# Will this change to a Trainium2 kernel pass its check?

The kernel runs 3 model parts in a row (beit, dsv2, gptneo) on the 8 cores of one Trainium2 chip. It is written with Tile and Bass and kept as a source tree under src/, which a build step joins into one file. The check builds it, runs it in the instruction-level simulator with the race detector on, and compares the outputs with a reference. The source before the change passes.

## The change

~~~diff
--- a/src/beit/attention.py
+++ b/src/beit/attention.py
@@ -6,7 +6,7 @@
 from src.common.softmax import attend
 ACT = mybir.ActivationFunctionType
 SCORES = (0, 1, 2, 6)
-def run(nc, arena, c, t, s, at):
+def run(nc, arena, c, t, s, at, more):
     bv = first_column("beit_b_v")
     own = (slice(0, 64), slice(64, 128))
     for n in (NUMBER["beit.hank0"], NUMBER["beit.hank1"]):
@@ -22,6 +22,8 @@
         q = slice(i * 128, (i + 1) * 128)
         if i == 0:
             nc.tensor.wait_ge(s.act, of_v[1])
+        if i == 3:
+            more()
         for r in range(4):
             for h in range(2):
                 mm = nc.tensor.matmul(arena.banks[4][own[h], q], t.v[:, r, own[h]], t.pt[:, h, r, q], start=r == 0, stop=r == 3)
--- a/src/beit/stages.py
+++ b/src/beit/stages.py
@@ -49,29 +49,30 @@
     with tc.tile_critical(name="beit_in", done=done):
         sp = k.load(done, "beit.wo", "beit.wo")
         sp = stream.own(nc, s, done, dsv2_loads.own_tiles(k.d, k.ins, k.on_sp), k.d.wkvo, sp)
-        k.load(done, "beit.bor", "dsv2.wqr", sp)
+        k.load(done, "beit.bor", "dsv2.wg0", sp)
         warm(nc, arena, c, 5, 12)
         at = norm_in.run(nc, arena, c, t, s)
         done.update({(s.dve, at[2] - 1): [c.cols_a[:]], (s.dve, at[2]): [c.cols_b[:]]})
         at = qkv.run(nc, arena, c, t, s, at)
-        at = mix.run(nc, arena, c, t, s, at)
-        settle(done, s, at, [t.x, t.h, t.hT, t.stats, t.aggr, t.small, t.wq, t.wk, t.wv, t.qT, t.kT, t.v, t.p, t.pt, t.mixT, t.hank,
+        at = mix.run(nc, arena, c, t, s, at, lambda: routing.gates(nc, arena, c, k.d, s))
+        settle(done, s, at, [k.d.grow, t.x, t.h, t.hT, t.stats, t.aggr, t.small, t.wq, t.wk, t.wv, t.qT, t.kT, t.v, t.p, t.pt, t.mixT, t.hank,
                              t.gb, c.eye, c.flip, c.ones, c.first, c.rows_a, c.rows_b, c.eps6, *arena.banks])
 def feed_forward(k):
     nc, tc, arena, c, s, t = k.nc, k.tc, k.arena, k.c, k.s, k.b
     land = [t.mixr, *mlp.landing(t), t.yall0, t.yall1, t.yall2, t.yall3, *dsv2.landing(k), k.d.rall, k.d.wkv]
     with tc.collective(replica_groups=EVERY, shared_outs=[x[:] for x in land], sems=15) as cc:
         scatter(cc, 0, t.mixr[:], t.mixT[:], "R p (S c) -> S p R c")
-        dsv2.route(k)
+        dsv2.count(k)
         own_rows(k)
         vectors(k)
         dsv2.columns(k)
+        dsv2.rank(k)
         dsv2.fold_query(k)
         done = {}
         with tc.tile_critical(name="beit_out", done=done):
             stream.behind(nc, t.mixr[:])
             k.load(done, "beit.wup", "beit.wdn")
-            warm(nc, arena, c, 6, 10)
+            warm(nc, arena, c, 6, 3)
             at = out_proj.project(nc, arena, c, t, s)
             warm(nc, arena, c, 6, 12)
             at = out_proj.norm(nc, arena, c, t, s, at)
@@ -88,7 +89,7 @@
         with tc.tile_critical(name="beit_mlp", done=done):
             nc.scalar.preload_act_table_set("gelu_apprx_tanh_and_others")
             stream.behind(nc, t.hall0[:])
-            k.load(done, "dsv2.sg1", "dsv2.wg2")
+            k.load(done, "dsv2.wg1", "dsv2.wg1")
             warm(nc, arena, c, 6, 1)
             at = mlp.up(nc, arena, c, t, s)
             done[(s.pe, at[0])] = [t.wup[:], *[x[:] for x in mlp.landing(t)]]
--- a/src/common/order.py
+++ b/src/common/order.py
@@ -1,10 +1,10 @@
 ORDER = (
     "beit.x0", "beit.x1", "beit.x2", "beit.x3", "beit.wq", "beit.wk", "beit.wv", "beit.hank0", "beit.hank1",
-    "beit.wo", "beit.bor", "beit.lsr", "dsv2.cos", "dsv2.sin", "dsv2.grow", "dsv2.lift", "dsv2.wqr",
+    "beit.wo", "beit.bor", "beit.lsr", "dsv2.cos", "dsv2.sin", "dsv2.grow", "dsv2.lift", "dsv2.wqr", "dsv2.sg1", "dsv2.wg0",
     "beit.wup", "beit.wdn",
-    "dsv2.sg1", "dsv2.wg2",
+    "dsv2.wg1",
     "gptneo.k0", "gptneo.k1", "dsv2.wo", "dsv2.su1",
-    "dsv2.wu1", "dsv2.wg1", "dsv2.wg0", "dsv2.wu0", "dsv2.wu4", "dsv2.wd0", "dsv2.wd1", "dsv2.wd2", "dsv2.wd3",
+    "dsv2.wu0", "dsv2.wu1", "dsv2.wg2", "dsv2.wu2", "dsv2.wd0", "dsv2.wd1", "dsv2.wd2", "dsv2.wd3",
     "gptneo.wq", "gptneo.wk", "gptneo.wv",
     "gptneo.v0", "gptneo.v1", "gptneo.wo",
 )
--- a/src/dsv2/config.py
+++ b/src/dsv2/config.py
@@ -1,6 +1,6 @@
 SCALE = 0.093819419
 HID_TILES = [128] * 6 + [112]
 TILES = 5, 4, 3, 0, 1, 2
-SPLIT = {"g": (("0", 0, 256), ("2", 256, 384), ("1", 384, 704)), "u": (("0", 0, 128), ("4", 128, 384), ("1", 384, 704))}
+SPLIT = {"g": (0, 3, 9, 16), "u": (0, 6, 11, 16)}
 PARTS = slice(0, 256), slice(256, 384)
 
--- a/src/dsv2/experts.py
+++ b/src/dsv2/experts.py
@@ -6,7 +6,7 @@
 ACT = mybir.ActivationFunctionType
 BANKS = {5: (0, 1), 4: (2, 3), 3: (4, 5), 0: (0, 1), 1: (2, 3), 2: (4, 5)}
 TURNED, SPREAD = 6, 7
-NEEDS = {5: ("wg1", "wu1"), 0: ("wg0", "wu0"), 1: ("wu4",), 2: ("wg2",)}
+NEEDS = {0: ("wg0", "wu0"), 3: ("wg1",), 6: ("wu1",), 9: ("wg2",), 11: ("wu2",)}
 def landed(t):
     return t.x0, t.x1, t.x2, t.x3
 def piece(t, a, m):
@@ -42,14 +42,15 @@
         inv_root(nc, self.s, self.h.at["act"], t.rstc[:], out, self.c.eps6[:], 1.0 / 2048)
         self.h.at["act"] += 2
         self.of["root",] = self.s.act, self.h.at["act"]
-    def rows(self, a, m, bank, on_act, free=()):
-        nc, t, tp = self.nc, self.t, self.arena.bank16(bank)
-        x, root = piece(t, a, m), t.rstc[:, a:a + 1]
+    def turn_rows(self, a, m, bank, *free):
+        nc, tp, x = self.nc, self.arena.bank16(bank), piece(self.t, a, m)
         self.wait(nc.tensor, *free)
         for r in range(8):
             last = nc.tensor.transpose(tp[:, r * 128:r * 128 + 128], x[:, r, :], self.c.eye[:])
         self.mark("pe", last, "turned", a, m)
-        dst, src = t.xr[:, a, :, m, :], tp.rearrange("p (r f) -> p r f", r=8)
+    def rows(self, a, m, bank, on_act):
+        nc, t, root = self.nc, self.t, self.t.rstc[:, a:a + 1]
+        dst, src = t.xr[:, a, :, m, :], self.arena.bank16(bank).rearrange("p (r f) -> p r f", r=8)
         engine = nc.scalar if on_act else nc.vector
         self.wait(engine, ("turned", a, m), ("root",))
         if on_act:
@@ -94,7 +95,6 @@
     def products(self, j, n):
         nc, i = self.nc, TILES.index(j)
         if n == 0:
-            arrived(nc.tensor, self.s, *("dsv2." + name for name in NEEDS.get(j, ())))
             self.wait(nc.tensor, *((("hs", x) for x in TILES[:i] if BANKS[x] == BANKS[j]) if i > 2 else [("xs", 14), ("xs", 15)]))
         for k in range(16):
             mm = self.product(j, n, k)
@@ -133,21 +133,25 @@
         for m in range(2):
             for a in range(2):
                 self.shared(a, m)
+        units = list(zip(range(4, 8), ((0, 0), (1, 0), (0, 1), (1, 1))))
+        for bank, (a, m) in units:
+            self.turn_rows(a, m, bank)
         self.roots()
         nc.scalar.preload_act_table_set("silu_and_others")
-        for bank, (a, m) in enumerate(((0, 0), (1, 0), (0, 1), (1, 1))):
-            self.rows(a, m, 4 + bank, bank == 1)
+        for bank, (a, m) in units:
+            self.rows(a, m, bank, bank == 5)
         for a in range(2):
             self.product_shared(a)
         for m in range(2):
-            self.rows(2, m, 4 + m, m == 1, [("xr", m, 0)])
+            self.turn_rows(2, m, 4 + m, ("xr", m, 0))
+            self.rows(2, m, 4 + m, m == 1)
             self.shared(2, m)
-        arrived(nc.tensor, s, *("dsv2." + name for name in NEEDS[5]))
         for k in range(4):
             self.selected(k)
         self.product_shared(2)
         for k in range(16):
             self.wait(nc.tensor, ("xs", k))
+            arrived(nc.tensor, s, *("dsv2." + name for name in NEEDS.get(k, ())))
             if k == 0:
                 self.wait(nc.tensor, *(("hids", a) for a in range(3)), ("root",))
             for j in TILES[0:2]:
--- a/src/dsv2/loads.py
+++ b/src/dsv2/loads.py
@@ -8,8 +8,8 @@
            "dsv2.wo": (t.wo[:], tiles(ins["dsv2_w_o"][:, :]), t.wo)}
     for w, name, a, b in ((t.wg, "g", "dsv2_w_gate", "dsv2_w_sg"), (t.wu, "u", "dsv2_w_up", "dsv2_w_su")):
         expert = tiles(ins[a][0, :, :])
-        for part, first, last in SPLIT[name]:
-            out[f"dsv2.w{name}{part}"] = (w[:, :, first:last], expert[:, :, first:last], w)
+        for part, (first, last) in enumerate(zip(SPLIT[name], SPLIT[name][1:])):
+            out[f"dsv2.w{name}{part}"] = (w[:, first:last, 0:704], expert[:, first:last, :], w)
         out[f"dsv2.s{name}1"] = (w[:, :, 704:880], tiles(ins[b][:, :]), w)
     down, shared = ins["dsv2_w_down"], ins["dsv2_w_sd"]
     out["dsv2.wd0"] = (t.wd[:, 0:5, :], tiles(down[0, 0:640, :]), t.wd)
--- a/src/dsv2/plan.py
+++ b/src/dsv2/plan.py
@@ -25,7 +25,7 @@
     "dsv2.st": ("const", 6528, [128, 384], BF16),
     "dsv2.sel": ("const", 4736, [128, 3, 128], BF16),
     "dsv2.lane": ("up", 0, [128, 1], F32),
-    "dsv2.most": ("up", 32, [128, 1], F32),
+    "dsv2.most": ("up", 32, [128, 4], F32),
     "dsv2.count": ("up", 64, [128, 1], I32),
     "dsv2.some": ("up", 6144, [128, 384], F32),
     "dsv2.rank": ("up", 7680, [128, 384], F32),
--- a/src/dsv2/routing.py
+++ b/src/dsv2/routing.py
@@ -5,23 +5,27 @@
 LEAST = 32
 def constants(nc, t):
     nc.gpsimd.iota(t.lane[:], [[0, 1]], base=1, channel_multiplier=1, allow_small_or_imprecise_dtypes=True)
-def rank(nc, arena, c, t, s):
-    gates = arena.bank(1, 384)
+def gates(nc, arena, c, t, s):
     landed(nc.tensor, s, "dsv2.grow")
-    nc.tensor.matmul(gates, c.ones[0:1, :], t.grow[:], start=True, stop=True).then_inc(s.pe, 1)
-    nc.vector.wait_ge(s.pe, 1)
-    nc.vector.tensor_scalar(t.some[:], gates, 0.0, None, ALU.not_equal).then_inc(s.dve, 1)
-    nc.vector.wait_ge(s.dve, 1)
+    nc.tensor.matmul(arena.bank(1, 384), c.ones[0:1, :], t.grow[:], start=True, stop=True)
+def count(nc, arena, t, s):
+    for a in range(3):
+        tokens = slice(a * 128, a * 128 + 128)
+        nc.vector.tensor_scalar(t.some[:, tokens], arena.bank(1, 384)[:, tokens], 0.0, None, ALU.not_equal, ALU.add,
+                                accum_out=t.most[:, a:a + 1]).then_inc(s.dve, 1)
+    nc.vector.wait_ge(s.dve, 3)
+    nc.vector.tensor_reduce(t.most[:, 3:4], t.most[:, 0:3], mybir.AxisListType.X, ALU.max).then_inc(s.dve, 1)
+    nc.vector.wait_ge(s.dve, 4)
+    nc.vector.tensor_scalar(t.count[:], t.most[:, 3:4], float(LEAST), None, ALU.max).then_inc(s.dve, 1)
+    return 0, 0, 5, 0
+def rank(nc, arena, t, s):
     for a in range(3):
         tile = t.some[:, a * 128:a * 128 + 128]
         nc.vector.tensor_tensor_scan(t.rank[:, a * 128:a * 128 + 128], tile, tile, 0.0, ALU.add, ALU.max).then_inc(s.dve, 1)
-    nc.vector.wait_ge(s.dve, 4)
-    nc.vector.tensor_reduce(t.most[:], t.rank[:, 127:384:128], mybir.AxisListType.X, ALU.max).then_inc(s.dve, 1)
-    nc.vector.wait_ge(s.dve, 5)
-    nc.vector.tensor_scalar(t.count[:], t.most[:], float(LEAST), None, ALU.max).then_inc(s.dve, 1)
+    nc.vector.tensor_copy(t.gates[:], arena.bank(1, 384)).then_inc(s.dve, 1)
+    nc.vector.wait_ge(s.dve, 3)
     nc.vector.scalar_tensor_tensor(t.st[:], t.rank[:], t.lane[:], t.some[:], ALU.is_equal, ALU.mult).then_inc(s.dve, 1)
-    nc.vector.tensor_copy(t.gates[:], gates).then_inc(s.dve, 1)
-    return 1, 0, 8, 0
+    return 0, 0, 5, 0
 def columns(nc, t, s):
     n = nc.tensor.value_load(t.count[0:1, 0:1], min_val=LEAST, max_val=128)
     one, three = nc.tensor.shape_register(0), nc.tensor.shape_register(1)
--- a/src/dsv2/start.py
+++ b/src/dsv2/start.py
@@ -16,11 +16,16 @@
     with k.tc.tile_critical(name="dsv2_fold_q", done=done):
         at = weights.fold_query(k.nc, k.c, t, s)
         settle(done, s, at, [t.half, t.wqr, t.wqc, k.c.cols_b])
-def route(k):
+def count(k):
     s, t, done = k.s, k.d, {}
-    with k.tc.tile_critical(name="dsv2_route", done=done):
-        at = routing.rank(k.nc, k.arena, k.c, t, s)
-        settle(done, s, at, [t.grow, t.some, t.rank, t.most, t.lane, t.count, t.gates, t.st, k.c.ones, k.arena.banks[1]])
+    with k.tc.tile_critical(name="dsv2_count", done=done):
+        at = routing.count(k.nc, k.arena, t, s)
+        settle(done, s, at, [t.some, t.most, t.count, k.arena.banks[1]])
+def rank(k):
+    s, t, done = k.s, k.d, {}
+    with k.tc.tile_critical(name="dsv2_rank", done=done):
+        at = routing.rank(k.nc, k.arena, t, s)
+        settle(done, s, at, [t.some, t.rank, t.lane, t.gates, t.st, k.arena.banks[1]])
 def columns(k):
     s, done = k.s, {}
     with k.tc.tile_critical(name="dsv2_columns", done=done):
~~~

## Review

The change moves the gate matmul into the attention mix, splits the routing into count and rank, and re-slices the expert weights by row. This call asks which files src/ holds.

~~~text
$ wc -l src/*
     1 src/NAME
    39 src/beit/attention.py
     3 src/beit/config.py
    55 src/beit/finish.py
    17 src/beit/loads.py
    48 src/beit/mlp.py
    72 src/beit/norm_in.py
    90 src/beit/out_proj.py
    59 src/beit/plan.py
    46 src/beit/qkv.py
   122 src/beit/stages.py
   206 src/build.py
    36 src/common/arena.py
    65 src/common/consts.py
    13 src/common/counts.py
     8 src/common/exchange.py
     6 src/common/norms.py
    11 src/common/order.py
    16 src/common/pe.py
    12 src/common/sems.py
    84 src/common/softmax.py
    23 src/common/stream.py
     3 src/common/warm.py
    28 src/dsv2/attention.py
     5 src/dsv2/config.py
    46 src/dsv2/down.py
   192 src/dsv2/experts.py
    24 src/dsv2/finish.py
    45 src/dsv2/latents.py
    23 src/dsv2/lift.py
    25 src/dsv2/loads.py
    68 src/dsv2/out_proj.py
   103 src/dsv2/plan.py
    29 src/dsv2/query.py
    37 src/dsv2/routing.py
   125 src/dsv2/stages.py
    36 src/dsv2/start.py
    64 src/dsv2/weights.py
    42 src/gptneo/attention.py
     1 src/gptneo/config.py
    10 src/gptneo/loads.py
    28 src/gptneo/norm.py
    33 src/gptneo/out_proj.py
    30 src/gptneo/plan.py
    31 src/gptneo/qkv.py
    85 src/gptneo/stages.py
    13 src/gptneo/weights.py
     6 src/main.py
    52 src/schedule.py
    12 src/shards.py
  2228 total
~~~

The listing gave 50 files, with src/beit/stages.py at 122 lines. This call asks in which order the critical sections stand in src/beit/stages.py and which tiles each one settles.

~~~text
$ cat -n src/beit/stages.py | sed -n '1,80p'
1	from src.beit import attention as mix
2	from src.beit import finish, loads, mlp, norm_in, out_proj, qkv
3	from src.common import consts, stream
4	from src.common.exchange import EVERY, gather, scatter
5	from src.common.sems import settle
6	from src.common.warm import warm
7	from src.dsv2 import loads as dsv2_loads
8	from src.dsv2 import routing
9	from src.dsv2 import start as dsv2
10	def flat(x):
11	    return x[:].rearrange("p r k c -> p r (k c)")
12	def start(k):
13	    nc, c, s, t, d = k.nc, k.c, k.s, k.b, k.d
14	    nc.scalar.preload_act_table_set("natural_log_exp_and_others")
15	    done = {}
16	    with k.tc.tile_critical(name="loads_in", done=done):
17	        consts.load_first(nc, c, s, k.ins)
18	        k.load(done, "beit.x0", "beit.hank1")
19	        consts.load_columns(nc, c, s, k.ins)
20	        k.on_sp = nc.sync.partition_id()
21	        nc.sync.nop().then_inc(s.sp, 1)
22	        nc.scalar.nop().then_inc(s.act, 1)
23	        done.update({(s.sp, 10): [c.rows_a[:], c.rows_b[:]], (s.act, 1): [c.first[:]]})
24	    with k.tc.tile_critical(name="pid_dve", done={(s.dve, 1): []}):
25	        k.on_dve = nc.vector.partition_id()
26	        nc.vector.nop().then_inc(s.dve, 1)
27	    consts.build(nc, c)
28	    routing.constants(nc, d)
29	    done = {}
30	    with k.tc.tile_critical(name="own", done=done):
31	        out_proj.choose(nc, c, t, s, k.on_dve)
32	        dsv2.choose(k)
33	        done.update({(s.dve, 2): [t.sel[:], c.eye[:]], (s.dve, 4): [d.mine[:]]})
34	def vectors(k):
35	    arena, c, s, t, done = k.arena, k.c, k.s, k.b, {}
36	    with k.tc.tile_critical(name="beit_vec", done=done):
37	        at = out_proj.vectors(k.nc, arena, c, t, s)
38	        settle(done, s, at, [t.lsa, t.lsr, t.bls, c.cols_a, c.ones, arena.banks[3]])
39	def own_rows(k):
40	    nc, s, t, done = k.nc, k.s, k.b, {}
41	    with k.tc.tile_critical(name="beit_own", done=done):
42	        out_proj.own_rows(nc, k.arena, t).then_inc(s.pe, 1)
43	        k.pid = nc.gpsimd.partition_id()
44	        nc.gpsimd.nop().then_inc(s.pool, 1)
45	        done.update({(s.pe, 1): [t.sel[:], t.x[:], k.arena.banks[5][:]], (s.pool, 1): []})
46	def attention(k):
47	    nc, tc, arena, c, s, t = k.nc, k.tc, k.arena, k.c, k.s, k.b
48	    done = {}
49	    with tc.tile_critical(name="beit_in", done=done):
50	        sp = k.load(done, "beit.wo", "beit.wo")
51	        sp = stream.own(nc, s, done, dsv2_loads.own_tiles(k.d, k.ins, k.on_sp), k.d.wkvo, sp)
52	        k.load(done, "beit.bor", "dsv2.wqr", sp)
53	        warm(nc, arena, c, 5, 12)
54	        at = norm_in.run(nc, arena, c, t, s)
55	        done.update({(s.dve, at[2] - 1): [c.cols_a[:]], (s.dve, at[2]): [c.cols_b[:]]})
56	        at = qkv.run(nc, arena, c, t, s, at)
57	        at = mix.run(nc, arena, c, t, s, at)
58	        settle(done, s, at, [t.x, t.h, t.hT, t.stats, t.aggr, t.small, t.wq, t.wk, t.wv, t.qT, t.kT, t.v, t.p, t.pt, t.mixT, t.hank,
59	                             t.gb, c.eye, c.flip, c.ones, c.first, c.rows_a, c.rows_b, c.eps6, *arena.banks])
60	def feed_forward(k):
61	    nc, tc, arena, c, s, t = k.nc, k.tc, k.arena, k.c, k.s, k.b
62	    land = [t.mixr, *mlp.landing(t), t.yall0, t.yall1, t.yall2, t.yall3, *dsv2.landing(k), k.d.rall, k.d.wkv]
63	    with tc.collective(replica_groups=EVERY, shared_outs=[x[:] for x in land], sems=15) as cc:
64	        scatter(cc, 0, t.mixr[:], t.mixT[:], "R p (S c) -> S p R c")
65	        dsv2.route(k)
66	        own_rows(k)
67	        vectors(k)
68	        dsv2.columns(k)
69	        dsv2.fold_query(k)
70	        done = {}
71	        with tc.tile_critical(name="beit_out", done=done):
72	            stream.behind(nc, t.mixr[:])
73	            k.load(done, "beit.wup", "beit.wdn")
74	            warm(nc, arena, c, 6, 10)
75	            at = out_proj.project(nc, arena, c, t, s)
76	            warm(nc, arena, c, 6, 12)
77	            at = out_proj.norm(nc, arena, c, t, s, at)
78	            done.update({(s.act, at[1] - 1): [t.hs0[:]], (s.dve, at[2] - 1): [t.hs1[:]], (s.act, at[1]): [t.hs2[:]], (s.dve, at[2]): [t.hs3[:]]})
79	            at = out_proj.turn_residual(nc, arena, c, t, s, at)
80	            settle(done, s, at, [t.mixr, t.wo, t.lsa, t.bor, t.x1, t.stats, t.aggr, t.small, t.hn, t.x1bT, t.bls, c.eye, c.eye32, c.halves, c.ones,
~~~

This call asks what src/beit/attention.py does on bank 1 and on the PE around the i == 3 block where the new call more() stands.

~~~text
$ cat -n src/beit/attention.py | sed -n '1,39p'
1	from concourse import mybir
2	from src.beit.qkv import values
3	from src.common.consts import first_column
4	from src.common.order import NUMBER
5	from src.common.sems import RING
6	from src.common.softmax import attend
7	ACT = mybir.ActivationFunctionType
8	SCORES = (0, 1, 2, 6)
9	def run(nc, arena, c, t, s, at):
10	    bv = first_column("beit_b_v")
11	    own = (slice(0, 64), slice(64, 128))
12	    for n in (NUMBER["beit.hank0"], NUMBER["beit.hank1"]):
13	        nc.tensor.wait_ge(s.ring[n % RING], 16 * (n // RING + 1))
14	    def scores(tiles):
15	        for n in tiles:
16	            lo = 384 - 128 * (n // 2)
17	            nc.tensor.matmul(arena.bank(SCORES[n % 4]), c.flip[:], t.hank[:, n % 2, lo:lo + 512], start=True, stop=False)
18	        for n in tiles:
19	            q = slice(n // 2 * 128, n // 2 * 128 + 128)
20	            nc.tensor.matmul(arena.bank(SCORES[n % 4]), t.qT[own[n % 2], q], t.kT[own[n % 2], :], start=False, stop=True).then_inc(s.pe, 1)
21	    def mix(i):
22	        q = slice(i * 128, (i + 1) * 128)
23	        if i == 0:
24	            nc.tensor.wait_ge(s.act, of_v[1])
25	        for r in range(4):
26	            for h in range(2):
27	                mm = nc.tensor.matmul(arena.banks[4][own[h], q], t.v[:, r, own[h]], t.pt[:, h, r, q], start=r == 0, stop=r == 3)
28	        mm.then_inc(s.pe, 1)
29	    def leave(i):
30	        q = slice(i * 128, (i + 1) * 128)
31	        nc.scalar.activation(t.mixT[:, q], arena.bank(4)[:, q], ACT.Identity, bias=c.cols_a[:, bv:bv + 1], scale=1.0).then_inc(s.act, 1)
32	    of_v = []
33	    nc.tensor.wait_ge(s.dve, at[2])
34	    nc.tensor.wait_ge(s.act, at[1])
35	    at, left = attend(nc, arena, c, s, at, [512] * 8, SCORES, 2, scores, t.p, t.small[:, 8:40], (3, 7),
36	                      lambda n: t.pt[:, n % 2, :, n // 2 * 128:n // 2 * 128 + 128], (0, 2, 4, 6),
37	                      {0: (5, (0, 1)), 1: (6, (2, 3)), 2: (7, (4, 5)), 3: (8, (6, 7))}, mix, leave,
38	                      (5, 6), lambda n, pe, act: values(nc, arena, t, s, n, pe, act, of_v))
39	    return at
~~~

The file src/beit/attention.py uses banks 0, 1, 2 and 6 for scores (line 8), so bank 1 is shared with more(). This call asks how attend orders the last scores in bank 1, their readers and mix(3).

~~~text
$ cat -n src/common/softmax.py | sed -n '1,80p'
1	from concourse import mybir
2	from src.common.pe import turn
3	from src.common.warm import warm
4	ALU = mybir.AluOpType
5	ACT = mybir.ActivationFunctionType
6	AX = mybir.AxisListType
7	def attend(nc, arena, c, s, at, widths, ring, group, scores, p, m, turned, dst, on_act, after, mix, leave, idle=None, fill=None):
8	    pe, act, dve, pool = at
9	    count, ahead = len(widths), len(ring) // group
10	    of_scores, of_exp, evac, left, due = {}, {}, {}, {}, []
11	    def form(g):
12	        tiles = range(g * group, min((g + 1) * group, count))
13	        scores(tiles)
14	        for i, n in enumerate(tiles):
15	            of_scores[n] = pe + i + 1
16	        return len(tiles)
17	    for g in range(ahead):
18	        pe += form(g)
19	    for n in range(-1, count + 1):
20	        if n + 1 < count:
21	            sb, pn, k = arena.bank(ring[(n + 1) % len(ring)], widths[n + 1]), p[:, (n + 1) % 3, 0:widths[n + 1]], 4 * n + 4
22	            nc.vector.wait_ge(s.pe, of_scores[n + 1])
23	            nc.vector.tensor_reduce(m[:, k:k + 1], sb, AX.X, ALU.max, negate=True).then_inc(s.dve, 1)
24	            dve += 1
25	            nc.scalar.wait_ge(s.dve, dve)
26	            nc.scalar.activation(pn, sb, ACT.Exp, bias=m[:, k:k + 1], scale=1.0, accum_out=m[:, k + 1:k + 2]).then_inc(s.act, 1)
27	            act += 1
28	            of_exp[n + 1] = act
29	        if 0 <= n < count:
30	            pn, k, w = p[:, n % 3, 0:widths[n]], 4 * n, widths[n]
31	            nc.vector.wait_ge(s.act, of_exp[n])
32	            nc.vector.reciprocal(m[:, k + 2:k + 3], m[:, k + 1:k + 2]).then_inc(s.dve, 1)
33	            nc.vector.wait_ge(s.dve, dve + 1)
34	            nc.vector.tensor_scalar(pn, pn, m[:, k + 2:k + 3], None, ALU.mult).then_inc(s.dve, 1)
35	            dve += 2
36	            nc.tensor.wait_ge(s.dve, dve)
37	            if n >= 2:
38	                nc.tensor.wait_ge(*evac[n - 2])
39	            tp = arena.bank16(turned[n % 2])
40	            turn(nc, tp, (pn[:, r * 128:(r + 1) * 128] for r in range(w // 128)), c.eye).then_inc(s.pe, 1)
41	            pe += 1
42	            of_turn = pe
43	            if (n + 1) % group == 0 and n + 1 + (ahead - 1) * group < count:
44	                pe += form((n + 1) // group + ahead - 1)
45	            if fill is not None:
46	                pe, act = fill(n, pe, act)
47	            if idle is not None and n >= idle[1]:
48	                warm(nc, arena, c, idle[0], 1)
49	        for h, ready in due:
50	            nc.scalar.wait_ge(s.pe, ready)
51	            leave(h)
52	            act += 1
53	            left[h] = act
54	        due = []
55	        if n >= 1:
56	            w = widths[n - 1]
57	            src = arena.bank16(turned[(n - 1) % 2])[:, 0:w].rearrange("p (r t) -> p r t", t=128)
58	            if n - 1 in on_act:
59	                nc.scalar.wait_ge(s.pe, before_turn)
60	                nc.scalar.copy(dst(n - 1), src).then_inc(s.act, 1)
61	                act += 1
62	                evac[n - 1] = (s.act, act)
63	            else:
64	                nc.vector.wait_ge(s.pe, before_turn)
65	                nc.vector.tensor_copy(dst(n - 1), src).then_inc(s.dve, 1)
66	                dve += 1
67	                evac[n - 1] = (s.dve, dve)
68	        if n >= 0:
69	            before_turn = of_turn
70	        for h, (last, tiles) in after.items():
71	            if n == last:
72	                for i in tiles:
73	                    nc.tensor.wait_ge(*evac[i])
74	                if h - 1 in left:
75	                    nc.tensor.wait_ge(s.act, left[h - 1])
76	                mix(h)
77	                pe += 1
78	                due.append((h, pe))
79	    for h, ready in due:
80	        nc.scalar.wait_ge(s.pe, ready)
~~~

In src/common/softmax.py lines 15 to 26 each score tile is read by a DVE reduction and an ACT exponential. This call asks what issue, landed and own in src/common/stream.py record and wait on.

~~~text
$ cat -n src/common/stream.py | sed -n '1,23p'
1	from src.common.order import NUMBER, ORDER
2	from src.common.sems import RING
3	def issue(nc, s, loads, done, first, last, at=0):
4	    numbers = range(NUMBER[first], NUMBER[last] + 1)
5	    for i, n in enumerate(numbers):
6	        dst, src, tensor = loads[ORDER[n]]
7	        if n >= RING:
8	            nc.sync.wait_ge(s.ring[n % RING], 16 * (n // RING))
9	        nc.sync.dma_start(dst, src).then_inc(s.ring[n % RING], 16)
10	        nc.sync.nop().then_inc(s.sp, 1)
11	        done[(s.sp, at + i + 1)] = [tensor[:]]
12	    return at + len(numbers)
13	def landed(engine, s, *names):
14	    for name in names:
15	        engine.wait_ge(s.ring[NUMBER[name] % RING], 16 * (NUMBER[name] // RING + 1))
16	def behind(nc, x):
17	    nc.sync.keepalive_nop([nc.sync.lower_ap(x)])
18	def own(nc, s, done, pairs, tensor, at):
19	    for dst, src in pairs:
20	        nc.sync.dma_start(dst, src).then_inc(s.own, 16)
21	    nc.sync.nop().then_inc(s.sp, 1)
22	    done[(s.sp, at + 1)] = [tensor[:]]
23	    return at + 1
~~~

This call asks at which region, offset and shape src/dsv2/plan.py places some, most, count, rank, grow, gates, wg and wu.

~~~text
$ cat -n src/dsv2/plan.py | sed -n '1,80p'
1	from src.common.arena import BF16, F32, I32
2	TABLE = {
3	    "dsv2.wqr": ("raw", 0, [128, 16, 384], BF16),
4	    "dsv2.wkv": ("raw", 12288, [128, 8, 576], BF16),
5	    "dsv2.wkvo": ("raw", 21504, [128, 2, 576], BF16),
6	    "dsv2.wkvs": ("raw", 23808, [128, 576], BF16),
7	    "dsv2.wqc": ("attn", 0, [128, 8, 512], BF16),
8	    "dsv2.lift": ("attn", 17408, [128, 4, 512], BF16),
9	    "dsv2.wo": ("attn", 21504, [128, 16, 256], BF16),
10	    "dsv2.wg": ("gate", 0, [128, 16, 880], BF16),
11	    "dsv2.wu": ("up", 0, [128, 16, 880], BF16),
12	    "dsv2.wd": ("down", 0, [128, 7, 2048], BF16),
13	    "dsv2.half": ("act", 2048, [128, 3, 384], F32),
14	    "dsv2.halfo": ("act", 2048, [128, 576], F32),
15	    "dsv2.gown": ("const", 9984, [128, 2], F32),
16	    "dsv2.mine": ("const", 10016, [128, 4], F32),
17	    "dsv2.qtab": ("const", 3200, [128, 384], F32),
18	    "dsv2.cs": ("const", 4736, [128, 3, 128], BF16),
19	    "dsv2.kcs": ("const", 5504, [64, 128], BF16),
20	    "dsv2.cst": ("const", 7296, [128, 2, 96], BF16),
21	    "dsv2.tab": ("const", 7680, [128, 384], BF16),
22	    "dsv2.town": ("const", 8448, [128, 64], BF16),
23	    "dsv2.grow": ("const", 8960, [1, 384], BF16),
24	    "dsv2.gates": ("const", 5760, [128, 384], BF16),
25	    "dsv2.st": ("const", 6528, [128, 384], BF16),
26	    "dsv2.sel": ("const", 4736, [128, 3, 128], BF16),
27	    "dsv2.lane": ("up", 0, [128, 1], F32),
28	    "dsv2.most": ("up", 32, [128, 1], F32),
29	    "dsv2.count": ("up", 64, [128, 1], I32),
30	    "dsv2.some": ("up", 6144, [128, 384], F32),
31	    "dsv2.rank": ("up", 7680, [128, 384], F32),
32	    "dsv2.lsrc": ("const", 7296, [128, 5, 64], BF16),
33	    "dsv2.latn": ("const", 7936, [64, 512], BF16),
34	    "dsv2.krot": ("const", 8960, [64, 2, 64], BF16),
35	    "dsv2.ktmp": ("const", 9216, [64, 2, 64], F32),
36	    "dsv2.small": ("const", 9728, [128, 64], F32),
37	    "dsv2.hT0": ("attn", 8192, [128, 8, 2, 64], BF16),
38	    "dsv2.hT1": ("attn", 10240, [128, 8, 2, 64], BF16),
39	    "dsv2.hT2": ("attn", 12288, [128, 8, 2, 64], BF16),
40	    "dsv2.hT3": ("attn", 14336, [128, 8, 2, 64], BF16),
41	    "dsv2.rall": ("act", 0, [1, 8, 64], F32),
42	    "dsv2.rq": ("act", 2048, [128, 384], F32),
43	    "dsv2.lat": ("early", 8192, [128, 8, 5, 64], BF16),
44	    "dsv2.mix0": ("early", 13312, [128, 8, 256], BF16),
45	    "dsv2.mix1": ("early", 17408, [128, 8, 128], BF16),
46	    "dsv2.mix2": ("early", 19456, [128, 8, 256], BF16),
47	    "dsv2.mix3": ("early", 23552, [128, 8, 128], BF16),
48	    "dsv2.resid": ("early", 25600, [128, 6, 2, 64], BF16),
49	    "dsv2.qn": ("early", 27648, [128, 2, 384], BF16),
50	    "dsv2.qr": ("early", 29184, [128, 2, 384], BF16),
51	    "dsv2.kn": ("early", 30720, [128, 2, 384], BF16),
52	    "dsv2.v": ("early", 32256, [128, 3, 256], BF16),
53	    "dsv2.pt": ("early", 33792, [128, 2, 3, 384], BF16),
54	    "dsv2.p": ("early", 38400, [128, 3, 384], BF16),
55	    "dsv2.latv": ("act", 2048, [128, 4, 384], BF16),
56	    "dsv2.mixs0": ("act", 5120, [128, 256], BF16),
57	    "dsv2.mixs1": ("act", 5632, [128, 128], BF16),
58	    "dsv2.mixs2": ("act", 5888, [128, 256], BF16),
59	    "dsv2.mixs3": ("act", 6400, [128, 128], BF16),
60	    "dsv2.x2T": ("raw", 24576, [128, 2, 384], F32),
61	    "dsv2.residg": ("act", 6656, [128, 2, 384], BF16),
62	    "dsv2.xgs0": ("early", 35328, [128, 256], BF16),
63	    "dsv2.xgs1": ("early", 35840, [128, 256], BF16),
64	    "dsv2.xgs2": ("early", 36352, [128, 128], BF16),
65	    "dsv2.xgs3": ("early", 36608, [128, 128], BF16),
66	    "dsv2.sq": ("early", 36864, [128, 2, 384], BF16),
67	    "dsv2.ssrow": ("early", 38400, [1, 384], F32),
68	    "dsv2.x2n": ("act", 5376, [128, 3, 256], F32),
69	    "dsv2.x0": ("raw", 8192, [128, 8, 256], BF16),
70	    "dsv2.x1": ("raw", 12288, [128, 8, 256], BF16),
71	    "dsv2.x2": ("act", 0, [128, 8, 128], BF16),
72	    "dsv2.x3": ("act", 2048, [128, 8, 128], BF16),
73	    "dsv2.xr": ("early", 0, [128, 3, 8, 2, 128], BF16),
74	    "dsv2.xs": ("early", 13312, [128, 16, 3, 128], BF16),
75	    "dsv2.ssall": ("early", 40960, [8, 384], F32),
76	    "dsv2.rstc": ("early", 27648, [128, 3], F32),
77	    "dsv2.sils": ("early", 27712, [128, 3, 176], BF16),
78	    "dsv2.hids": ("early", 28768, [128, 3, 176], BF16),
79	    "dsv2.sil": ("early", 29824, [128, 2, 384], BF16),
80	    "dsv2.hs": ("early", 31360, [128, 2, 384], BF16),
~~~

This call asks how the waits in src/dsv2/experts.py are made and which banks its turned and spread rows use.

~~~text
$ cat -n src/dsv2/experts.py | sed -n '1,80p'
1	from concourse import mybir
2	from src.common.norms import inv_root
3	from src.common.stream import landed as arrived
4	from src.dsv2.config import PARTS, TILES
5	ALU = mybir.AluOpType
6	ACT = mybir.ActivationFunctionType
7	BANKS = {5: (0, 1), 4: (2, 3), 3: (4, 5), 0: (0, 1), 1: (2, 3), 2: (4, 5)}
8	TURNED, SPREAD = 6, 7
9	NEEDS = {5: ("wg1", "wu1"), 0: ("wg0", "wu0"), 1: ("wu4",), 2: ("wg2",)}
10	def landed(t):
11	    return t.x0, t.x1, t.x2, t.x3
12	def piece(t, a, m):
13	    part = a // 2
14	    at = a * 128 - PARTS[part].start
15	    return landed(t)[2 * part + m][:, :, at:at + 128]
16	class Experts:
17	    def __init__(self, nc, arena, c, t, s, h, shapes):
18	        self.nc, self.arena, self.c, self.t, self.s, self.h = nc, arena, c, t, s, h
19	        self.one, self.three = shapes
20	        self.of = {}
21	    def mark(self, engine, inst, *key):
22	        self.of[key] = self.h.mark(engine, inst)
23	    def wait(self, engine, *keys):
24	        for key in keys:
25	            if key in self.of:
26	                engine.wait_ge(*self.of[key])
27	    def shared(self, a, m):
28	        nc, t = self.nc, self.t
29	        x = piece(t, a, m)
30	        for r in range(8):
31	            for n, w in enumerate((t.wg, t.wu)):
32	                mm = nc.tensor.matmul(self.arena.banks[a][:, n * 176:n * 176 + 176], x[:, r, :], w[:, 2 * r + m, 704:880],
33	                                      start=r == m == n == 0, stop=r == 7 and m == n == 1)
34	        if m:
35	            self.mark("pe", mm, "shared", a)
36	    def roots(self):
37	        nc, t, out = self.nc, self.t, self.arena.bank(3, 3)
38	        for a in range(3):
39	            mm = nc.tensor.matmul(out[:, a:a + 1], t.ssall[:, a * 128:a * 128 + 128], self.c.ones32[0:8, 0:1], start=True, stop=True)
40	        self.mark("pe", mm, "ss")
41	        self.wait(nc.scalar, ("ss",))
42	        inv_root(nc, self.s, self.h.at["act"], t.rstc[:], out, self.c.eps6[:], 1.0 / 2048)
43	        self.h.at["act"] += 2
44	        self.of["root",] = self.s.act, self.h.at["act"]
45	    def rows(self, a, m, bank, on_act, free=()):
46	        nc, t, tp = self.nc, self.t, self.arena.bank16(bank)
47	        x, root = piece(t, a, m), t.rstc[:, a:a + 1]
48	        self.wait(nc.tensor, *free)
49	        for r in range(8):
50	            last = nc.tensor.transpose(tp[:, r * 128:r * 128 + 128], x[:, r, :], self.c.eye[:])
51	        self.mark("pe", last, "turned", a, m)
52	        dst, src = t.xr[:, a, :, m, :], tp.rearrange("p (r f) -> p r f", r=8)
53	        engine = nc.scalar if on_act else nc.vector
54	        self.wait(engine, ("turned", a, m), ("root",))
55	        if on_act:
56	            self.mark("act", nc.scalar.activation(dst, src, ACT.Copy, scale=root), "xr", a, m)
57	        else:
58	            self.mark("dve", nc.vector.tensor_scalar(dst, src, root, None, ALU.mult), "xr", a, m)
59	    def product_shared(self, a):
60	        nc, t, bank, root = self.nc, self.t, self.arena.banks[a], self.t.rstc[:, a:a + 1]
61	        self.wait(nc.scalar, ("shared", a), ("root",))
62	        self.mark("act", nc.scalar.activation(t.sils[:, a, :], bank[:, 0:176], ACT.Silu, scale=root), "sils", a)
63	        self.wait(nc.vector, ("sils", a))
64	        self.mark("dve", nc.vector.scalar_tensor_tensor(t.hids[:, a, :], bank[:, 176:352], root, t.sils[:, a, :], ALU.mult, ALU.mult), "hids", a)
65	    def turn_shared(self):
66	        nc, t, tp = self.nc, self.t, self.arena.bank16(SPREAD)
67	        self.wait(nc.tensor, *(("hids", a) for a in range(3)), ("xs", 15))
68	        for a in range(3):
69	            nc.tensor.transpose(tp[64:128, 512 + a * 128:640 + a * 128], t.hids[:, a, 0:64], self.c.eye[:])
70	        for a in range(3):
71	            last = nc.tensor.transpose(tp[0:112, a * 128:a * 128 + 128], t.hids[:, a, 64:176], self.c.eye[:])
72	        self.mark("pe", last, "turned shared")
73	        self.wait(nc.vector, ("turned shared",))
74	        self.mark("dve", nc.vector.tensor_copy(t.hid[64:128, 5, :], tp[64:128, 512:896]), "five")
75	        self.mark("dve", nc.vector.tensor_copy(t.hid6[0:112, :], tp[0:112, 0:384]), "spread")
76	    def selected(self, k):
77	        nc, t, bank = self.nc, self.t, self.arena.banks[4 + k % 4]
78	        self.wait(nc.tensor, *((("xr", a, m) for a in range(3) for m in range(2)) if k == 0 else [("xs", k - 4)]))
79	        for a in range(3):
80	            mm = nc.tensor.matmul(bank[:, a * 128:a * 128 + 128].shape_from_register(self.one), t.xr[:, a, k // 2, k % 2, :],
~~~

This call asks in which order the critical sections of src/dsv2/stages.py run, and which tensors the expert section settles.

~~~text
$ cat -n src/dsv2/stages.py | sed -n '1,80p'
1	from contextlib import contextmanager
2	from src.beit import stages as beit
3	from src.common import stream
4	from src.common.counts import Counts, finish
5	from src.common.exchange import EVERY, gather, scatter
6	from src.common.sems import settle
7	from src.common.warm import warm
8	from src.dsv2 import attention as mix
9	from src.dsv2.start import landing
10	from src.dsv2.config import PARTS
11	from src.dsv2 import down as out_sums, experts as hidden, finish as total, latents, lift, out_proj, query
12	from src.gptneo import stages as gptneo
13	def attention(k):
14	    nc, tc, arena, c, s, t = k.nc, k.tc, k.arena, k.c, k.s, k.d
15	    with tc.collective(replica_groups=EVERY, shared_outs=[x[:] for x in (t.lat, t.mix0, t.mix1, t.mix2, t.mix3)], sems=5) as cc:
16	        done = {}
17	        with tc.tile_critical(name="dsv2_entry", done=done):
18	            nc.sync.wait_ge(s.pe, 5)
19	            k.load(done, "gptneo.k0", "dsv2.su1")
20	            warm(nc, arena, c, 1, 3)
21	            at = latents.norm(nc, arena, c, t, s)
22	            query.piece(nc, arena, t, 0)
23	            query.piece(nc, arena, t, 1)
24	            at = latents.turn(nc, arena, c, t, s, at)
25	            done[(s.dve, at[2])] = [t.lsrc[:], arena.banks[0][:], arena.banks[7][:]]
26	            query.piece(nc, arena, t, 2)
27	            at = query.roots(nc, arena, c, t, s, at)
28	            done[(s.dve, at[2])] = [arena.banks[3][:]]
29	            at = query.last_piece(nc, arena, t, s, at)
30	            settle(done, s, at, [t.wqc, t.latn, t.ktmp, t.krot, t.kcs, t.small, *landing(k), t.rall, t.rq, t.qn, t.qr, t.qtab,
31	                                 c.eye, c.ones, c.ones32, c.cols_b, c.eps6, *[arena.banks[i] for i in (1, 2, 4, 5)]])
32	        gather(cc, 4, beit.flat(t.lat), t.lsrc[:].rearrange("p k c -> p (k c)"))
33	        beit.rows(k)
34	        done = {}
35	        with tc.tile_critical(name="dsv2_mix", done=done):
36	            warm(nc, arena, c, 1, 4)
37	            at = lift.run(nc, arena, c, t, s)
38	            at, left = mix.run(nc, arena, c, t, s, at)
39	            for n, x in enumerate(mix.sent(t)):
40	                finish(done, (s.act, left[n]), x)
41	            settle(done, s, at, [t.lat, t.latv, t.lift, t.kn, t.v, t.qn, t.qr, t.p, t.pt, t.small,
42	                                 c.eye, c.ones, c.mask, *arena.banks])
43	        for n, (dst, src) in enumerate(zip((t.mix0, t.mix1, t.mix2, t.mix3), mix.sent(t))):
44	            gather(cc, n, dst[:], src[:])
45	        for h in range(2):
46	            gptneo.keys(k, h)
47	def experts(k):
48	    nc, tc, arena, c, s, t = k.nc, k.tc, k.arena, k.c, k.s, k.d
49	    with tc.collective(replica_groups=EVERY, shared_outs=[x[:] for x in (*hidden.landed(t), t.ssall)], sems=5) as cc:
50	        done = {}
51	        with tc.tile_critical(name="dsv2_out", done=done):
52	            warm(nc, arena, c, 5, 3)
53	            at = out_proj.run(nc, arena, c, t, s)
54	            done.update({(s.dve, 6): [t.xgs0[:]], (s.dve, 7): [t.xgs1[:]], (s.dve, 9): [t.xgs2[:]], (s.dve, 10): [t.xgs3[:]], (s.dve, 11): [t.x2T[:]]})
55	            settle(done, s, at, [t.wo, t.mix0, t.mix1, t.mix2, t.mix3, *landing(k), t.mine, t.resid, t.residg, c.cols_b, c.ones, c.eye,
56	                                 *[arena.banks[i] for i in (0, 1, 4, 5)]])
57	        for n, (dst, src) in enumerate(zip(hidden.landed(t), out_proj.sent(t))):
58	            gather(cc, n, dst[:], src[:])
59	        done = {}
60	        with tc.tile_critical(name="dsv2_ss", done=done):
61	            at = out_proj.squares(nc, arena, c, t, s)
62	            done[(s.dve, 2)] = [t.x2T[:]]
63	            settle(done, s, at, [t.sq, t.ssrow, c.ones, c.eye, arena.banks[2], arena.banks[3]])
64	        gather(cc, 4, t.ssall[:], t.ssrow[:], "R p c -> S (R p) c")
65	    done = {}
66	    with tc.tile_critical(name="dsv2_x2rows", done=done):
67	        at = total.residual_rows(nc, arena, c, t, s)
68	        settle(done, s, at, [t.x2T, t.x2n, c.eye32, arena.banks[5], arena.banks[6]])
69	    done, h = {}, Counts(s)
70	    k.tile = out_sums.Rows(nc, arena, t, s, None, 0)
71	    with tc.tile_critical(name="dsv2_up", done=done):
72	        stream.behind(nc, t.x0[:])
73	        k.load(done, "dsv2.wu1", "gptneo.wv")
74	        warm(nc, arena, c, 7, 3)
75	        of_products = hidden.Experts(nc, arena, c, t, s, h, k.slots).run(k.tile.fill)
76	        finish(done, of_products, t.wg, t.wu, t.xs)
77	        settle(done, s, h.last(), [*hidden.landed(t), t.xr, t.xs, t.ssall, t.rstc, t.gates, t.st, t.sel, t.sils, t.hids, t.sil, t.hs, t.hT, t.hid, t.hid6,
78	                                   t.wd, c.ones, c.eye, c.ones32, c.eps6, *arena.banks])
79	@contextmanager
80	def sums(k):
~~~

This call asks how src/common/sems.py defines RING, and what settle does with the counts that a section returns, given that count and rank now return 0, 0, 5, 0.

~~~text
$ cat -n src/common/sems.py | sed -n '1,12p'
1	RING = 24
2	class Sems:
3	    def __init__(self, tc):
4	        self.pe, self.act, self.dve, self.pool, self.sp = (tc.alloc_semaphore(n) for n in ("pe", "act", "dve", "pool", "sp"))
5	        self.own = tc.alloc_semaphore("own")
6	        self.first = tc.alloc_semaphore("first")
7	        self.cols_a, self.cols_b = tc.alloc_semaphore("cols_a"), tc.alloc_semaphore("cols_b")
8	        self.ring = [tc.alloc_semaphore(f"ring{i}") for i in range(RING)]
9	def settle(done, s, at, tensors):
10	    for sem, value in zip((s.pe, s.act, s.dve, s.pool), at):
11	        if value:
12	            done.setdefault((sem, value), []).extend(x[:] for x in tensors)
~~~

The load calls seen so far name x0 to hank1, wo, bor to wqr, wup to wdn, k0 to su1 and wu1 to gptneo.wv; in the new ORDER wu0 lies between su1 and wu1. This call asks whether any other load call exists.

~~~text
$ grep -rnE 'k\.load\(|\.issue\(|stream\.issue|stream\.own|SPLIT|"wu|wu0|dma_start\(' src
src/gptneo/stages.py:85:    k.nc.scalar.dma_start(k.outs[2][:, :].flatten().rearrange("(b p f) -> p b f", b=2, p=128), t.o[:])
src/schedule.py:24:        return stream.issue(self.nc, self.s, self.loads, done, first, last, at)
src/schedule.py:28:                self.nc.sync.dma_start(dst, src)
src/common/stream.py:9:        nc.sync.dma_start(dst, src).then_inc(s.ring[n % RING], 16)
src/common/stream.py:20:        nc.sync.dma_start(dst, src).then_inc(s.own, 16)
src/common/order.py:7:    "dsv2.wu1", "dsv2.wg1", "dsv2.wg0", "dsv2.wu0", "dsv2.wu4", "dsv2.wd0", "dsv2.wd1", "dsv2.wd2", "dsv2.wd3",
src/common/consts.py:52:            nc.sync.dma_start(rows[at:at + n, :], ins[key][:].rearrange("(k p) -> k p", p=P)).then_inc(sem, 16)
src/common/consts.py:56:        nc.scalar.dma_start(c.first[:, n, :], ins[key][:].rearrange("(p k) -> p k", k=8)).then_inc(s.first, 16)
src/beit/stages.py:18:        k.load(done, "beit.x0", "beit.hank1")
src/beit/stages.py:50:        sp = k.load(done, "beit.wo", "beit.wo")
src/beit/stages.py:51:        sp = stream.own(nc, s, done, dsv2_loads.own_tiles(k.d, k.ins, k.on_sp), k.d.wkvo, sp)
src/beit/stages.py:52:        k.load(done, "beit.bor", "dsv2.wqr", sp)
src/beit/stages.py:73:            k.load(done, "beit.wup", "beit.wdn")
src/beit/stages.py:91:            k.load(done, "dsv2.sg1", "dsv2.wg2")
src/beit/loads.py:13:    for name, w, key in (("wo", t.wo, "w_o"), ("wup", t.wup, "w_up"), ("wdn", t.wdn, "w_down")):
src/dsv2/stages.py:19:            k.load(done, "gptneo.k0", "dsv2.su1")
src/dsv2/stages.py:73:        k.load(done, "dsv2.wu1", "gptneo.wv")
src/dsv2/stages.py:98:            k.load(done, "gptneo.v0", "gptneo.wo")
src/dsv2/experts.py:9:NEEDS = {5: ("wg1", "wu1"), 0: ("wg0", "wu0"), 1: ("wu4",), 2: ("wg2",)}
src/dsv2/config.py:4:SPLIT = {"g": (("0", 0, 256), ("2", 256, 384), ("1", 384, 704)), "u": (("0", 0, 128), ("4", 128, 384), ("1", 384, 704))}
src/dsv2/loads.py:2:from src.dsv2.config import SPLIT
src/dsv2/loads.py:11:        for part, first, last in SPLIT[name]:
~~~

The list shows eight k.load calls in the source before the change; with the ranges as the diff edits them and its new ORDER, none reaches wu0. This call asks for the bank use of values in src/beit/qkv.py.

~~~text
$ cat -n src/beit/qkv.py | sed -n '1,46p'
1	from concourse import mybir
2	from src.beit import config
3	from src.beit.norm_in import ON_ACT
4	from src.common.consts import first_column
5	from src.common.order import NUMBER
6	from src.common.pe import accumulate
7	from src.common.sems import RING
8	ALU = mybir.AluOpType
9	ACT = mybir.ActivationFunctionType
10	def run(nc, arena, c, t, s, at):
11	    pe, act, dve, pool = at
12	    bq, bk = first_column("beit_b_q"), first_column("beit_b_k")
13	    for n in (NUMBER["beit.wq"], NUMBER["beit.wk"]):
14	        nc.tensor.wait_ge(s.ring[n % RING], 16 * (n // RING + 1))
15	    for k in range(8):
16	        on_act = sum(j in ON_ACT for j in range(k + 1))
17	        nc.tensor.wait_ge(s.act, act - 4 + on_act)
18	        nc.tensor.wait_ge(s.dve, dve - 6 + k + 1 - on_act)
19	        for bank, w in ((4, t.wq), (5, t.wk)):
20	            mm = nc.tensor.matmul(arena.bank(bank), w[:, k, :], t.hT[:, k, :], start=k == 0, stop=k == 7)
21	            if k == 7:
22	                mm.then_inc(s.pe, 1)
23	    nc.vector.wait_ge(s.dve, dve)
24	    nc.vector.wait_ge(s.pe, pe + 1)
25	    nc.vector.tensor_scalar(t.qT[:], arena.bank(4), c.cols_a[:, bq:bq + 1], config.SCALE, ALU.add, ALU.mult).then_inc(s.dve, 1)
26	    nc.scalar.wait_ge(s.dve, dve)
27	    nc.scalar.wait_ge(s.pe, pe + 2)
28	    nc.scalar.activation(t.kT[:], arena.bank(5), ACT.Identity, bias=c.cols_a[:, bk:bk + 1], scale=1.0).then_inc(s.act, 1)
29	    return pe + 2, act + 1, dve + 1, pool
30	def values(nc, arena, t, s, r, pe, act, of_v):
31	    if r == 0:
32	        load = NUMBER["beit.wv"]
33	        nc.tensor.wait_ge(s.ring[load % RING], 16 * (load // RING + 1))
34	    if r == 4:
35	        nc.scalar.wait_ge(s.pe, of_v[0])
36	        nc.scalar.copy(t.v[:, :, :], arena.bank(5).rearrange("p (r e) -> p r e", r=4)).then_inc(s.act, 1)
37	        of_v.append(act + 1)
38	        return pe, act + 1
39	    if r > 4:
40	        return pe, act
41	    mm = accumulate(nc, arena.bank(5)[:, r * 128:(r + 1) * 128], ((t.hT[:, k, r * 128:(r + 1) * 128], t.wv[:, k, :]) for k in range(8)))
42	    if r < 3:
43	        return pe, act
44	    mm.then_inc(s.pe, 1)
45	    of_v.append(pe + 1)
46	    return pe + 1, act
~~~

The question left is whether the changed kernel stops at the wait for wu0.

## Verdict

1. The change reorders ORDER, cuts wg and wu by row, waits for them inside the expert k loop, and moves the gate matmul into beit_in.
2. Weightiest risk: the new ORDER puts wu0 at 26, between su1 (25) and wu1 (27). The grep lists the k.load calls. src/dsv2/stages.py line 19 still ends at su1 and line 73 still starts at wu1; the change edits neither. Before, wu1 followed su1 directly, so no entry was skipped. Now wu0 is never issued.
3. RING is 24 (sems.py line 1), so wu0 uses ring[2]. Entry 2, beit.x2, adds 16. landed (stream.py line 15) waits for 16 * (26 // 24 + 1) = 32. NEEDS[0] makes PE wait for that at k == 0; no increment comes, and PE stops.
4. Bank 1: attention.py line 8 gives it to scores 1 and 5. more() follows mix(3)'s waits for tiles 6 and 7, after both readers (softmax.py lines 21 to 38, 70 to 73). Values use bank 5, vectors bank 3. Closed.
5. The wider most: it ends at 48, before count at 64. In rank, st waits for three scans. Closed.
6. Outcome: deadlock in dsv2_up.

Forecast: deadlock.

## The check

~~~text
tile_stack_beit_dsv2_gptneo.py: 48 modules, 2087 lines
E   concourse.bass_interp.DeadlockException: Deadlock detected!
Core 7 deadlocked waiting for Sem101 (pe), sem=122 is_ge 153 in I-4762
Core 7 deadlocked waiting for Sem112 (ring2), sem=16 is_ge 32 in I-2165
Core 7 deadlocked waiting for Sem101 (pe), sem=122 is_ge 124 in I-2187
Core 7 deadlocked waiting for Sem101 (pe), sem=122 is_ge 123 in I-2176
Core 7 deadlocked waiting for Sem101 (pe), sem=122 is_ge 156 in I-4787
(cores stuck: [0, 1, 2, 3, 4, 5, 6, 7]; every core's waits and its program are in check.log)
1 failed
~~~

## Finding the cause

The run stopped on ring2 at 16 where 32 is awaited, on every core. This call asks which load ranges and which ORDER lines the changed source holds.

~~~text
$ grep -rnE 'k\.load\(|"dsv2\.w[ug][0-9]"|"dsv2\.su1"' src
src/common/order.py:3:    "beit.wo", "beit.bor", "beit.lsr", "dsv2.cos", "dsv2.sin", "dsv2.grow", "dsv2.lift", "dsv2.wqr", "dsv2.sg1", "dsv2.wg0",
src/common/order.py:5:    "dsv2.wg1",
src/common/order.py:6:    "gptneo.k0", "gptneo.k1", "dsv2.wo", "dsv2.su1",
src/common/order.py:7:    "dsv2.wu0", "dsv2.wu1", "dsv2.wg2", "dsv2.wu2", "dsv2.wd0", "dsv2.wd1", "dsv2.wd2", "dsv2.wd3",
src/beit/stages.py:18:        k.load(done, "beit.x0", "beit.hank1")
src/beit/stages.py:50:        sp = k.load(done, "beit.wo", "beit.wo")
src/beit/stages.py:52:        k.load(done, "beit.bor", "dsv2.wg0", sp)
src/beit/stages.py:74:            k.load(done, "beit.wup", "beit.wdn")
src/beit/stages.py:92:            k.load(done, "dsv2.wg1", "dsv2.wg1")
src/dsv2/stages.py:19:            k.load(done, "gptneo.k0", "dsv2.su1")
src/dsv2/stages.py:73:        k.load(done, "dsv2.wu1", "gptneo.wv")
src/dsv2/stages.py:98:            k.load(done, "gptneo.v0", "gptneo.wo")
src/dsv2/experts.py:132:        arrived(nc.tensor, s, "dsv2.sg1", "dsv2.su1")
~~~

This call asks which semaphores the stuck engines of core 0 wait on in check.log, and whether a ring other than ring2 falls short of its count.

~~~text
$ grep -rnE 'Core 0 deadlocked|ring2|Warning|warning' check.log
18: Core 7 deadlocked waiting for Sem112 (ring2), sem=16 is_ge 32 in instruction I-2165
102: I-2201:  PE Matmult wait:S[ring21]>=16 out=[dt.float32@bank0_set:[[512, 128], [1, 384]]$shape1] in=[dt.bfloat16@timed_kernel/dsv2.xs_235_set+1152:[[6144, 128], [1, 384]]$shape1, dt.bfloat16@timed_kernel/dsv2.wg_171_set+3280:[[14080, 128], [1, 128]]] start_tensor_calc=False stop_tensor_calc=False tile_size=(128, 12
306: Core 4 deadlocked waiting for Sem112 (ring2), sem=16 is_ge 32 in instruction I-2165
389: I-2201:  PE Matmult wait:S[ring21]>=16 out=[dt.float32@bank0_set:[[512, 128], [1, 384]]$shape1] in=[dt.bfloat16@timed_kernel/dsv2.xs_235_set+1152:[[6144, 128], [1, 384]]$shape1, dt.bfloat16@timed_kernel/dsv2.wg_171_set+3280:[[14080, 128], [1, 128]]] start_tensor_calc=False stop_tensor_calc=False tile_size=(128, 12
846: Core 2 deadlocked waiting for Sem112 (ring2), sem=16 is_ge 32 in instruction I-2165
1010: I-2201:  PE Matmult wait:S[ring21]>=16 out=[dt.float32@bank0_set:[[512, 128], [1, 384]]$shape1] in=[dt.bfloat16@timed_kernel/dsv2.xs_235_set+1152:[[6144, 128], [1, 384]]$shape1, dt.bfloat16@timed_kernel/dsv2.wg_171_set+3280:[[14080, 128], [1, 128]]] start_tensor_calc=False stop_tensor_calc=False tile_size=(128, 1
1087: Core 6 deadlocked waiting for Sem112 (ring2), sem=16 is_ge 32 in instruction I-2165
1236: I-2201:  PE Matmult wait:S[ring21]>=16 out=[dt.float32@bank0_set:[[512, 128], [1, 384]]$shape1] in=[dt.bfloat16@timed_kernel/dsv2.xs_235_set+1152:[[6144, 128], [1, 384]]$shape1, dt.bfloat16@timed_kernel/dsv2.wg_171_set+3280:[[14080, 128], [1, 128]]] start_tensor_calc=False stop_tensor_calc=False tile_size=(128, 1
1689: I-2893:  PE Matmult out=[dt.float32@bank5_set:[[512, 128], [1, 16]]] in=[dt.bfloat16@timed_kernel/gpt [WORKER 1] Core 0 deadlocked
1690: Core 0 deadlocked waiting for Sem101 (pe), sem=122 is_ge 153 in instruction I-4762
1691: Core 0 deadlocked waiting for Sem101 (pe), sem=122 is_ge 156 in instruction I-4787
1692: Core 0 deadlocked waiting for Sem112 (ring2), sem=16 is_ge 32 in instruction I-2165
1693: Core 0 deadlocked waiting for Sem101 (pe), sem=122 is_ge 124 in instruction I-2187
1694: Core 0 deadlocked waiting for Sem101 (pe), sem=122 is_ge 123 in instruction I-2176
1765: Core 5 deadlocked waiting for Sem112 (ring2), sem=16 is_ge 32 in instruction I-2165
2027: I-2201:  PE Matmult wait:S[ring21]>=16 out=[dt.float32@bank0_set:[[512, 128], [1, 384]]$shape1] in=[dt.bfloat16@timed_kernel/dsv2.xs_235_set+1152:[[6144, 128], [1, 384]]$shape1, dt.bfloat16@timed_kernel/dsv2.wg_171_set+3280:[[14080, 128], [1, 128]]] start_tensor_calc=False stop_tensor_calc=False tile_size=(128, 1
2053: I-2201:  PE Matmult wait:S[ring21]>=16 out=[dt.float32@bank0_set:[[512, 128], [1, 384]]$shape1] in=[dt.bfloat16@timed_kernel/dsv2.xs_235_set+1152:[[6144, 128], [1, 384]]$shape1, dt.bfloat16@timed_kernel/dsv2.wg_171_set+3280:[[14080, 128], [1, 128]]] start_tensor_calc=False stop_tensor_calc=False tile_size=(128, 1
[cut]
~~~

The list shows that the range at src/dsv2/stages.py line 73 starts at wu1, and check.log shows core 0 on ring2 at 16 against 32; the further waits shown for it are for pe at 122. This patch asks whether starting that range at wu0 lets the kernel finish.

On every core PE stands at I-2165 and waits for ring2 at 32 while it holds 16. The wait comes from landed on dsv2.wu0, demanded by NEEDS[0] at k == 0 in src/dsv2/experts.py. In the new ORDER wu0 has number 26, so it uses ring[26 % 24], ring2, and needs 16 * (1 + 1) = 32; beit.x2, number 2, gave the 16. The change put wu0 in front of wu1 at src/common/order.py line 7, but src/dsv2/stages.py line 19 ends its range at su1 (25) and line 73 starts its range at wu1 (27). The load of wu0 is thus never issued, PE stops, and the engines that wait for pe above 122 stop behind it.

~~~diff
--- a/src/dsv2/stages.py
+++ b/src/dsv2/stages.py
@@ -70,7 +70,7 @@
     k.tile = out_sums.Rows(nc, arena, t, s, None, 0)
     with tc.tile_critical(name="dsv2_up", done=done):
         stream.behind(nc, t.x0[:])
-        k.load(done, "dsv2.wu1", "gptneo.wv")
+        k.load(done, "dsv2.wu0", "gptneo.wv")
         warm(nc, arena, c, 7, 3)
         of_products = hidden.Experts(nc, arena, c, t, s, h, k.slots).run(k.tile.fill)
         finish(done, of_products, t.wg, t.wu, t.xs)
~~~

With wu0 issued first in dsv2_up, ring2 likely reaches 32, PE likely passes the wait at k == 0 and the kernel likely finishes and passes. The remaining risk is the accumulator write of accum_out in the count section, which this run had already gone past without a report.

~~~text
tile_stack_beit_dsv2_gptneo.py: 48 modules, 2087 lines
Relative error of output 0 in the simulator: 3.510e-03
Relative error of output 1 in the simulator: 5.961e-03
Relative error of output 2 in the simulator: 6.558e-03
1 passed
~~~

## Why

The change put dsv2.wu0 in front of dsv2.wu1 in src/common/order.py, as entry 26, but left the ranges in src/dsv2/stages.py alone: one ended at dsv2.su1 (25), the next began at dsv2.wu1 (27). The load of wu0 was therefore never issued. NEEDS[0] in src/dsv2/experts.py makes PE wait for it at k == 0; with RING at 24 that is ring2 at 32, and beit.x2, entry 2, had supplied only 16. The run deadlocked with all eight cores stuck and ring2 at 16 in the printed ring2 waits. Starting the second range at dsv2.wu0, with nothing else edited, made the check pass. Before the change and in the version that passed, the k.load ranges together cover every entry of ORDER; in the version that deadlocked they skipped wu0, on which PE waited.

Read before the verdict: src/beit/stages.py:1-80, src/beit/attention.py:1-39, src/common/softmax.py:1-80, src/common/stream.py:1-23, src/dsv2/plan.py:1-80, src/dsv2/experts.py:1-80, src/dsv2/stages.py:1-80, src/common/sems.py:1-12, src/beit/qkv.py:1-46.
